# Will this change to a Trainium2 kernel pass its check?

The kernel runs 4 model parts in a row (deberta, fastc, griffin, zamba) on the 8 cores of one Trainium2 chip. It is written with Tile and Bass and kept as a source tree under src/, which a build step joins into one file. The check builds it, runs it in the instruction-level simulator with the race detector on, and compares the outputs with a reference. The source before the change passes.

## The change

~~~diff
--- a/src/deberta/attention.py
+++ b/src/deberta/attention.py
@@ -1,11 +1,16 @@
 from src.common import heads
 from src.common.norm import begin_rows
+from src.deberta import qkv
 from src.deberta.config import H, HALVES, T
-def attend(k, n):
+def attend(k, n, ws):
     pair = lambda name: (k[name + "0"], k[name + "1"])
     bias = k["cols0"][:, 12:18]
     counts = [n]
     def between(h):
+        if h == 2:
+            counts.append(qkv.queries(k, counts[-1], 1, ws, 7))
+        if h == 3:
+            k.nc.tensor.wait_ge(k.dve, counts[-1][2])
         if h == 8:
             counts.append(heads.scale(k, counts[-1], 0, H, 0, k["mix"], T))
         if h == 10:
--- a/src/deberta/qkv.py
+++ b/src/deberta/qkv.py
@@ -48,7 +48,7 @@
         nc.vector.tensor_tensor(out=k[f"keys_own{half}"][:], in0=ps, in1=bias, op=ALU.add).then_inc(k.dve, 1)
         done[(k.dve, v + 2 + half)] = [k[f"keys_own{half}"][:]]
     return p + 3, a, v + 3, g
-def queries(k, n, half, ws):
+def queries(k, n, half, ws, bank):
     p, a, v, g = n
     nc, b8 = k.nc, k["stat"][:, 56:62]
     if half == 0:
@@ -56,7 +56,7 @@
         v += 1
         nc.vector.wait_ge(k.dve, v)
     half_ready(k, WQ, half)
-    ps = by_feature(k, ws.view(FIRST + WQ, C, D), half, 0, T, 4 + half)
+    ps = by_feature(k, ws.view(FIRST + WQ, C, D), half, 0, T, bank)
     bias = b8[:, 3 * half : 3 * half + 3].unsqueeze(2).to_broadcast([128, 3, T])
     nc.vector.wait_ge(k.pe, p + 1)
     for odd in range(2):
--- a/src/deberta/sections.py
+++ b/src/deberta/sections.py
@@ -23,9 +23,8 @@
         n = build_consts(k)
         n = qkv.turn_x(k, n)
         n = qkv.keys(k, n, ws, done)
-        n = qkv.queries(k, n, 0, ws)
+        n = qkv.queries(k, n, 0, ws, 4)
         n = qkv.values(k, n, ws, done)
-        n = qkv.queries(k, n, 1, ws)
         close(k, done, n, "ident twice rev ones ones32 half cols0 stat x16 xT qz vrows vrows2 w0 w1 w2 banks0 banks1 banks2 banks3")
     for half in range(2):
         gather(k, k[f"keys{half}"][:], k[f"keys_own{half}"][:], "R p m t -> S p R m t")
@@ -37,7 +36,7 @@
             load.load_bias(k, j)
         for i in range(3, 12):
             ws.load(i, loads[i], done)
-        n = attention.attend(k, (0, 0, 0, 0))
+        n = attention.attend(k, (0, 0, 0, 0), ws)
         n = ffn.project(k, n, ws)
         f_plan.load_behind_deberta(k, ws, done, n)
         load_rows(k, k["vrows2"], g_load.rows(k) + z_load.rows(k), k.got[3])
@@ -46,6 +45,6 @@
         n = ffn.normed(k, n)
         n = f_load.turn_small(k, n)
         n = ffn.ffn(k, n, ws)
-        close(k, done, n, plan.MAIN + " " + f_plan.PREPARED + " ident rev ones half cols0 stat banks0 banks1 banks2 banks3")
+        close(k, done, n, plan.MAIN + " xT " + f_plan.PREPARED + " ident rev ones half cols0 stat banks0 banks1 banks2 banks3")
     return signal(k, [k[name] for name in "pos0 pos1 pos2 pos3 row_bo row_bdown row_gm row_bm".split()])
 
--- a/src/fastc/plan.py
+++ b/src/fastc/plan.py
@@ -51,6 +51,7 @@
     return out
 def load_behind_deberta(k, ws, done, n):
     nc, parts = k.nc, loads(k.ins)
+    nc.sync.wait_ge(k.pe, 1)
     for i in range(3):
         ws.load(FIRST + i, parts[i], done)
     nc.sync.wait_ge(k.pe, n[0])
~~~

## Review

The diff moves the second call of qkv.queries from the first section into attention.attend and passes it bank 7. From src/deberta/qkv.py, which the diff edits: which semaphores does queries wait on and increment, which tiles does it read and write, and how is its bank used?

~~~text
$ cat -n src/deberta/qkv.py | sed -n '1,80p'
1	from concourse import mybir
2	from src.deberta.config import C, D, EDGE, FIRST, OWN, T, WK, WQ, WV
3	ALU = mybir.AluOpType
4	VECTORS = 54
5	def turn_x(k, n):
6	    p, a, v, g = n
7	    nc, ps = k.nc, k.bank16(7)[:, 0 : C * T]
8	    nc.tensor.wait_ge(k.pool, g)
9	    nc.tensor.wait_ge(k.got[0], 48)
10	    for c in range(C):
11	        mm = nc.tensor.transpose(ps[:, c * T : c * T + T], k["x16"][0:T, c * 128 : c * 128 + 128], k["ident"][0:T, 0:T])
12	    mm.then_inc(k.pe, 1)
13	    nc.vector.wait_ge(k.pe, p + 1)
14	    nc.vector.tensor_copy(out=k["xT"][:], in_=ps.rearrange("p (c t) -> p c t", t=T)).then_inc(k.dve, 1)
15	    return p + 1, a, v + 1, g
16	def turn_vectors(k, p):
17	    nc, cols = k.nc, k.bank16(6)[:, 0:VECTORS]
18	    nc.tensor.wait_ge(k.got[1], 96)
19	    nc.tensor.transpose(cols, k["vrows"][0:VECTORS, :], k["ident"][0:VECTORS, 0:VECTORS]).then_inc(k.pe, 1)
20	    nc.vector.wait_ge(k.pe, p + 1)
21	    nc.vector.tensor_copy(out=k["cols0"][:, 0:VECTORS], in_=cols).then_inc(k.dve, 1)
22	def by_feature(k, w, half, lo, n, bank):
23	    ps = k.bank(bank)[:, 0 : 3 * n].rearrange("p (m t) -> p m t", t=n)
24	    for m in range(3):
25	        for c in range(C):
26	            f = (3 * half + m) * 128
27	            mm = k.nc.tensor.matmul(ps[:, m, :], lhsT=w[:, c, f : f + 128], rhs=k["xT"][:, c, lo : lo + n], start=c == 0, stop=c == C - 1)
28	    mm.then_inc(k.pe, 1)
29	    return ps
30	def half_ready(k, load, half):
31	    k.nc.tensor.wait_ge(k.got[8 + 2 * load + half], 16)
32	def load(k, ws, load, half, src):
33	    f = slice(384 * half, 384 * half + 384)
34	    dst = ws.view(FIRST + load, C, D)[:, :, f]
35	    k.nc.sync.dma_start(out=dst, in_=src[:, f].rearrange("(c p) n -> p c n", p=128)).then_inc(k.got[8 + 2 * load + half], 16)
36	def keys(k, n, ws, done):
37	    p, a, v, g = n
38	    nc = k.nc
39	    nc.tensor.wait_ge(k.dve, v)
40	    for half in range(2):
41	        half_ready(k, WK, half)
42	        ps = by_feature(k, ws.view(FIRST + WK, C, D), half, EDGE, OWN, half)
43	        if half == 0:
44	            turn_vectors(k, p + 1)
45	            nc.vector.wait_ge(k.dve, v + 1)
46	        bias = k["cols0"][:, 3 * half : 3 * half + 3].unsqueeze(2).to_broadcast([128, 3, OWN])
47	        nc.vector.wait_ge(k.pe, p + 1 + 2 * half)
48	        nc.vector.tensor_tensor(out=k[f"keys_own{half}"][:], in0=ps, in1=bias, op=ALU.add).then_inc(k.dve, 1)
49	        done[(k.dve, v + 2 + half)] = [k[f"keys_own{half}"][:]]
50	    return p + 3, a, v + 3, g
51	def queries(k, n, half, ws):
52	    p, a, v, g = n
53	    nc, b8 = k.nc, k["stat"][:, 56:62]
54	    if half == 0:
55	        nc.vector.tensor_scalar(out=b8, in0=k["cols0"][:, 6:12], scalar1=0.125, scalar2=None, op0=ALU.mult).then_inc(k.dve, 1)
56	        v += 1
57	        nc.vector.wait_ge(k.dve, v)
58	    half_ready(k, WQ, half)
59	    ps = by_feature(k, ws.view(FIRST + WQ, C, D), half, 0, T, 4 + half)
60	    bias = b8[:, 3 * half : 3 * half + 3].unsqueeze(2).to_broadcast([128, 3, T])
61	    nc.vector.wait_ge(k.pe, p + 1)
62	    for odd in range(2):
63	        rows, first = slice(64 * odd, 64 * odd + 64), 6 * half + odd
64	        out = k["qz"][rows, first : first + 5 : 2, :]
65	        nc.vector.scalar_tensor_tensor(out=out, in0=ps[rows, :, ::-1], scalar=0.125, in1=bias[rows], op0=ALU.mult, op1=ALU.add).then_inc(k.dve, 1)
66	    return p + 1, a, v + 2, g
67	def values(k, n, ws, done):
68	    p, a, v, g = n
69	    nc, w = k.nc, ws.view(FIRST + WV, C, D)
70	    for half in range(2):
71	        f, ps = slice(384 * half, 384 * half + 384), k.bank(2 + half)[0:OWN, 0:384]
72	        half_ready(k, WV, half)
73	        for c in range(C):
74	            mm = nc.tensor.matmul(ps, lhsT=k["xT"][:, c, EDGE : EDGE + OWN], rhs=w[:, c, f], start=c == 0, stop=c == C - 1)
75	        mm.then_inc(k.pe, 1)
76	        nc.scalar.wait_ge(k.pe, p + 1 + half)
77	        nc.scalar.copy(out=k[f"values_own{half}"][0:OWN, :], in_=ps).then_inc(k.act, 1)
78	        done[(k.act, a + 1 + half)] = [k[f"values_own{half}"][:]]
79	    return p + 2, a + 2, v, g
~~~

qkv.py showed queries at lines 51-66: half 1 waits for a k.got semaphore, multiplies xT into a bank with one k.pe increment, reads stat columns 59:62 on the vector engine and writes qz planes with two k.dve increments. From the diff's hunk in src/deberta/attention.py: which counts does between carry?

~~~text
$ cat -n src/deberta/attention.py | sed -n '1,60p'
1	from src.common import heads
2	from src.common.norm import begin_rows
3	from src.deberta.config import H, HALVES, T
4	def attend(k, n):
5	    pair = lambda name: (k[name + "0"], k[name + "1"])
6	    bias = k["cols0"][:, 12:18]
7	    counts = [n]
8	    def between(h):
9	        if h == 8:
10	            counts.append(heads.scale(k, counts[-1], 0, H, 0, k["mix"], T))
11	        if h == 10:
12	            counts.append(heads.turn_back(k, counts[-1], H, 0, k["mix"], k["mixT"], k["rev"], bias, T))
13	    def pos(h):
14	        if h in (3, 6, 9):
15	            k.nc.vector.wait_ge(k.got[4 + h // 3], 48)
16	        return k[f"pos{h // 3}"][0:T, h % 3, :]
17	    heads.attend(k, 0, H, pair("keys"), pair("values"), k["qz"], pair("p"), pair("pt"), pair("s"), pos, T, between)
18	    for i, (lo, w) in enumerate(HALVES):
19	        begin_rows(k, k.bank(i)[0:T, 0:w], k["x16"][0:T, lo : lo + w], k["row_bo"][:, lo : lo + w], k["ident"])
20	    n = heads.scale(k, counts[-1], 0, H, 1, k["mix"], T)
21	    return heads.turn_back(k, n, H, 1, k["mix"], k["mixT"], k["rev"], bias, T)
~~~

The call of queries in qkv.py is now reached from attention.attend, and the diff's hunks in src/deberta/sections.py remove it from the first section. From those hunks: which section closes with which tiles, and what stands between the former and the new place of the call?

~~~text
$ cat -n src/deberta/sections.py | sed -n '1,60p'
1	from src.common.consts import build_consts
2	from src.common.exchange import gather, signal
3	from src.common.section import close, section
4	from src.common.vectors import load_rows
5	from src.deberta import attention, ffn, load, plan, qkv
6	from src.fastc import load as f_load
7	from src.fastc import plan as f_plan
8	from src.griffin import load as g_load
9	from src.zamba import load as z_load
10	def run(k, ws):
11	    nc, loads = k.nc, plan.loads(k.ins)
12	    with section(k, "d_keys") as done:
13	        w = [k.ins["deberta_w_" + name] for name in "kqv"]
14	        qkv.load(k, ws, 0, 0, w[0])
15	        k.pid_act, k.pid_sp = nc.scalar.partition_id(), nc.sync.partition_id()
16	        load.load_rows(k, done)
17	        nc.sync.wait_ge(k.got[0], 48)
18	        for i, half in ((0, 1), (1, 0), (2, 0), (2, 1), (1, 1)):
19	            qkv.load(k, ws, i, half, w[i])
20	        load.load_bias(k, 0)
21	        done[(k.got[4], 48)] = [k["pos0"][:]]
22	        f_load.load_small(k, done)
23	        n = build_consts(k)
24	        n = qkv.turn_x(k, n)
25	        n = qkv.keys(k, n, ws, done)
26	        n = qkv.queries(k, n, 0, ws)
27	        n = qkv.values(k, n, ws, done)
28	        n = qkv.queries(k, n, 1, ws)
29	        close(k, done, n, "ident twice rev ones ones32 half cols0 stat x16 xT qz vrows vrows2 w0 w1 w2 banks0 banks1 banks2 banks3")
30	    for half in range(2):
31	        gather(k, k[f"keys{half}"][:], k[f"keys_own{half}"][:], "R p m t -> S p R m t")
32	    for half in range(2):
33	        gather(k, k[f"values{half}"][:], k[f"values_own{half}"][0:96, :], "R (c i) f -> S (R i) c f", c=6)
34	    with section(k, "d_main") as done:
35	        nc.sync.wait_ge(k.scored, 1)
36	        for j in range(1, 4):
37	            load.load_bias(k, j)
38	        for i in range(3, 12):
39	            ws.load(i, loads[i], done)
40	        n = attention.attend(k, (0, 0, 0, 0))
41	        n = ffn.project(k, n, ws)
42	        f_plan.load_behind_deberta(k, ws, done, n)
43	        load_rows(k, k["vrows2"], g_load.rows(k) + z_load.rows(k), k.got[3])
44	        z_load.load_small(k, k.got[3])
45	        done[(k.got[3], 16 * 27)] = [k[name][:] for name in ("vrows2", "z_wdt", "z_heads")]
46	        n = ffn.normed(k, n)
47	        n = f_load.turn_small(k, n)
48	        n = ffn.ffn(k, n, ws)
49	        close(k, done, n, plan.MAIN + " " + f_plan.PREPARED + " ident rev ones half cols0 stat banks0 banks1 banks2 banks3")
50	    return signal(k, [k[name] for name in "pos0 pos1 pos2 pos3 row_bo row_bdown row_gm row_bm".split()])
~~~

attention.py showed counts starting at the n given, and heads.attend called at line 17 with between; sections.py showed d_main starting from zeros after d_keys closes. From line 17: how does heads.attend order between(h) with its own counts, and which banks are in use when h is 2 and 3?

~~~text
$ cat -n src/common/heads.py | sed -n '1,80p'
1	from concourse import mybir
2	ALU = mybir.AluOpType
3	ACT = mybir.ActivationFunctionType
4	E = 64
5	N = 96
6	B = 6
7	def attend(k, q, heads, keys, values, qz, p, pt, neg, pos, T, between):
8	    nc, st = k.nc, k["stat"]
9	    per = heads // 2
10	    psum = lambda h: k.ps[h % 2][0:T, :].rearrange("p (r x) -> p r x", x=128)[:, :, 0:N]
11	    turned = lambda h: k.bank16(4 + h % 2)[:, 0 : B * T].rearrange("p (c t) -> p c t", t=T)
12	    def score(h):
13	        m, mine = h // 2, keys[h // per]
14	        for half in range(2):
15	            r = slice(4 * half, 4 * half + 4)
16	            mm = nc.tensor.matmul(psum(h)[:, r, :], lhsT=qz[:, h, :], rhs=mine[:, r, m % (per // 2), :], start=True, stop=True)
17	        mm.then_inc(k.scored, 1)
18	    def maximum(h):
19	        top = st[0:T, h : h + 1]
20	        nc.vector.wait_ge(k.scored, q + h + 1)
21	        if pos is None:
22	            op = nc.vector.tensor_reduce(out=top, in_=psum(h), axis=mybir.AxisListType.XY, op=ALU.max, negate=True)
23	        else:
24	            by_core = lambda ap: ap.rearrange("p (r x) -> p r x", x=N)
25	            op = nc.vector.tensor_tensor_reduce(
26	                out=by_core(neg[h % 2][0:T, :]), in0=psum(h), in1=by_core(pos(h)), scale=-1.0, scalar=3e38, op0=ALU.add, op1=ALU.min, accum_out=top
27	            )
28	        op.then_inc(k.topped, 1)
29	    def exponential(h):
30	        blocks = lambda ap: ap.rearrange("p r (c i) -> p r c i", i=16)
31	        src = psum(h) if pos is None else neg[h % 2][0:T, :].rearrange("p (r x) -> p r x", x=N)
32	        out = p[h % 2][0:T, :].rearrange("p (c r i) -> p r c i", c=B, r=8)
33	        nc.scalar.wait_ge(k.topped, q + h + 1)
34	        nc.scalar.activation(
35	            out=out, in_=blocks(src), func=ACT.Exp, bias=st[0:T, h : h + 1], scale=1.0 if pos is None else -1.0, accum_out=st[0:T, 16 + h : 17 + h]
36	        ).then_inc(k.exped, 1)
37	    def turn(h):
38	        nc.tensor.wait_ge(k.exped, q + h + 1)
39	        for c in range(B):
40	            mm = nc.tensor.transpose(turned(h)[:, c, :], p[h % 2][0:T, c * 128 : c * 128 + 128], k["ident"][0:T, 0:T])
41	        mm.then_inc(k.turned, 1)
42	    def mix(h):
43	        out = k.bank(6 + h // per)[0:T, (h % per) * E : (h % per) * E + E]
44	        nc.tensor.wait_ge((k.copied0, k.copied1)[h % 2], q // 2 + h // 2 + 1)
45	        for c in range(B):
46	            mm = nc.tensor.matmul(out, lhsT=pt[h % 2][:, c, :], rhs=values[h // per][:, c, h % per * E : h % per * E + E], start=c == 0, stop=c == B - 1)
47	        mm.then_inc(k.mixed, 1)
48	    nc.scalar.preload_act_table(ACT.Exp)
49	    score(0)
50	    score(1)
51	    maximum(0)
52	    maximum(1)
53	    exponential(0)
54	    for h in range(heads):
55	        turn(h)
56	        if h + 2 < heads:
57	            score(h + 2)
58	        if h:
59	            mix(h - 1)
60	        if h % 2 == 0:
61	            nc.vector.wait_ge(k.turned, q + h + 1)
62	            nc.vector.tensor_copy(out=pt[0][:], in_=turned(h)).then_inc(k.copied0, 1)
63	        if h + 2 < heads:
64	            maximum(h + 2)
65	        if h + 1 < heads:
66	            exponential(h + 1)
67	        if h % 2:
68	            nc.scalar.wait_ge(k.turned, q + h + 1)
69	            nc.scalar.copy(out=pt[1][:], in_=turned(h)).then_inc(k.copied1, 1)
70	        between(h)
71	    mix(heads - 1)
72	def scale(k, n, q, heads, i, mix, T):
73	    p, a, v, g = n
74	    nc, st, per = k.nc, k["stat"], heads // 2
75	    by_head = lambda ap: ap.rearrange("p (h e) -> p h e", e=E)
76	    at = per * i
77	    nc.vector.wait_ge(k.exped, q + at + per)
78	    nc.vector.reciprocal(out=st[0:T, 40 + at : 40 + at + per], in_=st[0:T, 16 + at : 16 + at + per]).then_inc(k.dve, 1)
79	    nc.vector.wait_ge(k.mixed, q + at + per)
80	    nc.vector.wait_ge(k.dve, v + 1)
~~~

sections.py showed that d_keys closes at line 29 before d_main opens at line 34, with queries of half 1 now inside d_main. From the import at its line 3: what does close do with the tiles that it is given?

~~~text
$ cat -n src/common/section.py | sed -n '1,80p'
1	from contextlib import contextmanager
2	@contextmanager
3	def section(k, name):
4	    done = {}
5	    with k.tc.tile_critical(name=name, done=done):
6	        yield done
7	def close(k, done, n, names):
8	    tensors = [k[name] for name in names.split()]
9	    for sem, count in zip((k.pe, k.act, k.dve, k.pool), n):
10	        if count:
11	            done.setdefault((sem, count), []).extend(t[:] for t in tensors)
~~~

heads.py and section.py showed that score(6) is issued at h == 4, that mix uses bank 6 + h // per, and that close only fills done; whether a section clears semaphores they did not show. The hazards still open are xT bytes, the weight view of WQ, stat 56:62, qz planes, bank 7, the k.got wait across sections and the k.pe wait on sync. From xT in the diff: where is xT placed?

~~~text
$ grep -rnE 'xT\b|"stat"|"qz"|\bqz\b|semaphore|sem_clear|alloc_sem|\bFIRST\b|\bWQ\b|\.got\b =|PREPARED =|MAIN =' src
src/griffin/handover.py:8:    nc, st, y1 = k.nc, k["stat"], k["y1"][0:T, :]
src/griffin/config.py:11:FIRST = 24
src/griffin/plan.py:2:from src.griffin.config import A, B, CH, FF, FIRST, GU, KC, M, N, PART, TAPS, UD
src/griffin/plan.py:48:    return ws.slots[(FIRST + load) % len(ws.slots)][:, at : at + blocks * width].rearrange("p (c n) -> p c n", n=width)
src/deberta/config.py:10:FIRST = 0
src/deberta/config.py:11:WK, WQ, WV, WO, UP, DOWN = 0, 1, 2, 3, 4, 8
src/deberta/sections.py:29:        close(k, done, n, "ident twice rev ones ones32 half cols0 stat x16 xT qz vrows vrows2 w0 w1 w2 banks0 banks1 banks2 banks3")
src/deberta/plan.py:6:    k.place_all(LAST, [("stat", (128, 64), F32), ("y0", (128, D), BF), ("vrows", (128, 128), BF), ("vrows1", (128, 128), BF), ("vrows2", (128, 128), BF)])
src/deberta/plan.py:12:    ("xT", (128, C, T), BF),
src/deberta/plan.py:15:    ("qz", (128, H, T), BF),
src/deberta/plan.py:23:    ("mixT", (128, C, T), BF),
src/deberta/plan.py:30:MAIN = "x16 qz s0 s1 p0 p1 pt0 pt1 mix mixT norm x1T wide_gm wide_bm row_gm row_bm row_bo row_bdown hidT keys0 keys1 values0 values1 pos0 pos1 pos2 pos3 y0"
src/deberta/attention.py:12:            counts.append(heads.turn_back(k, counts[-1], H, 0, k["mix"], k["mixT"], k["rev"], bias, T))
src/deberta/attention.py:17:    heads.attend(k, 0, H, pair("keys"), pair("values"), k["qz"], pair("p"), pair("pt"), pair("s"), pos, T, between)
src/deberta/attention.py:21:    return heads.turn_back(k, n, H, 1, k["mix"], k["mixT"], k["rev"], bias, T)
src/deberta/ffn.py:4:from src.deberta.config import C, D, DOWN, EPS, FF, FIRST, HALVES, T, UP, WO
src/deberta/ffn.py:9:    w = ws.view(FIRST + WO, C, D)
src/deberta/ffn.py:14:            mm = k.nc.tensor.matmul(k.bank(i)[0:T, 0:width], lhsT=k["mixT"][:, c, :], rhs=w[:, c, lo : lo + width], start=False, stop=c == C - 1)
src/deberta/ffn.py:27:        return ws.view(FIRST + UP + h // C, C, D)[:, :, h % C * 128 : h % C * 128 + 128]
src/deberta/ffn.py:31:        return ws.view(FIRST + DOWN + h // C, C, D)[:, h % C, :]
src/deberta/qkv.py:2:from src.deberta.config import C, D, EDGE, FIRST, OWN, T, WK, WQ, WV
src/deberta/qkv.py:14:    nc.vector.tensor_copy(out=k["xT"][:], in_=ps.rearrange("p (c t) -> p c t", t=T)).then_inc(k.dve, 1)
src/deberta/qkv.py:27:            mm = k.nc.tensor.matmul(ps[:, m, :], lhsT=w[:, c, f : f + 128], rhs=k["xT"][:, c, lo : lo + n], start=c == 0, stop=c == C - 1)
src/deberta/qkv.py:34:    dst = ws.view(FIRST + load, C, D)[:, :, f]
src/deberta/qkv.py:42:        ps = by_feature(k, ws.view(FIRST + WK, C, D), half, EDGE, OWN, half)
src/deberta/qkv.py:53:    nc, b8 = k.nc, k["stat"][:, 56:62]
src/deberta/qkv.py:58:    half_ready(k, WQ, half)
src/deberta/qkv.py:59:    ps = by_feature(k, ws.view(FIRST + WQ, C, D), half, 0, T, 4 + half)
src/deberta/qkv.py:64:        out = k["qz"][rows, first : first + 5 : 2, :]
src/deberta/qkv.py:69:    nc, w = k.nc, ws.view(FIRST + WV, C, D)
src/deberta/qkv.py:74:            mm = nc.tensor.matmul(ps, lhsT=k["xT"][:, c, EDGE : EDGE + OWN], rhs=w[:, c, f], start=c == 0, stop=c == C - 1)
src/common/norm.py:11:def begin_turned(k, out, xT, row):
src/common/norm.py:14:    for c in range(xT.shape[1]):
src/common/norm.py:15:        k.nc.tensor.matmul(out[:, c * 128 : c * 128 + 128], lhsT=xT[:, c, :], rhs=k["ident"][:], start=False, stop=False)
src/common/norm.py:20:        k.nc.vector.bn_stats(out=k["stat"][0 : x.shape[0], 6 * i : 6 * i + 6], in_=x).then_inc(k.dve, 1)
src/common/norm.py:24:    nc, s = k.nc, k["stat"]
src/common/norm.py:34:    nc, s, half = k.nc, k["stat"], width // 256
src/common/norm.py:69:    nc, s = k.nc, k["stat"]
src/common/arena.py:21:        self.pe, self.act, self.dve, self.pool = (tc.alloc_semaphore("count_" + n) for n in ("pe", "act", "dve", "pool"))
src/common/arena.py:23:            setattr(self, name, tc.alloc_semaphore(name))
(83 lines in all)
~~~

The grep showed the xT placement at src/deberta/plan.py line 12, with MAIN at line 30 lacking xT, and semaphores made in src/common/arena.py. From the xT line in the plan: in what order do xT, qz, stat and the tiles of d_main follow?

~~~text
$ cat -n src/deberta/plan.py | sed -n '1,70p'
1	from src.common.arena import BF, F32, GA, GB, LAST, WORK
2	from src.deberta.config import C, D, FF, H, OWN, T
3	def place(k):
4	    k.place_all(GA, [*[(f"keys{i}", (128, 8, C // 2, OWN), BF) for i in range(2)], *[(f"values{i}", (128, C, D // 2), BF) for i in range(2)]])
5	    k.place_all(GB, [(f"pos{j}", (128, 3, D), BF) for j in range(4)] + [(n, (1, D), BF) for n in ("row_bo", "row_bdown", "row_gm", "row_bm")])
6	    k.place_all(LAST, [("stat", (128, 64), F32), ("y0", (128, D), BF), ("vrows", (128, 128), BF), ("vrows1", (128, 128), BF), ("vrows2", (128, 128), BF)])
7	    end = k.place_all(WORK, OWN_TENSORS)
8	    assert end <= LAST, end - WORK
9	    return end
10	OWN_TENSORS = [
11	    ("x16", (128, D), BF),
12	    ("xT", (128, C, T), BF),
13	    *[(f"keys_own{i}", (128, C // 2, OWN), BF) for i in range(2)],
14	    *[(f"values_own{i}", (128, D // 2), BF) for i in range(2)],
15	    ("qz", (128, H, T), BF),
16	    ("s0", (128, D), F32),
17	    ("s1", (128, D), F32),
18	    ("p0", (128, D), BF),
19	    ("p1", (128, D), BF),
20	    ("pt0", (128, C, T), BF),
21	    ("pt1", (128, C, T), BF),
22	    ("mix", (128, D), BF),
23	    ("mixT", (128, C, T), BF),
24	    ("norm", (128, D), BF),
25	    ("x1T", (128, C, T), BF),
26	    ("wide_gm", (128, D), F32),
27	    ("wide_bm", (128, D), F32),
28	    ("hidT", (128, FF // 128, T), BF),
29	]
30	MAIN = "x16 qz s0 s1 p0 p1 pt0 pt1 mix mixT norm x1T wide_gm wide_bm row_gm row_bm row_bo row_bdown hidT keys0 keys1 values0 values1 pos0 pos1 pos2 pos3 y0"
31	def loads(ins):
32	    w = lambda n: ins["deberta_w_" + n]
33	    out = [[("", 0, D, w(n)[:, :])] for n in ("k", "q", "v", "o")]
34	    out += [[("", 0, D, w("up")[:, D * j : D * j + D])] for j in range(4)]
35	    out += [[("", 0, D, w("down")[D * j : D * j + D, :])] for j in range(4)]
36	    return out
37	def columns(ins):
38	    v = lambda n: ins["deberta_" + n]
39	    return {"b_k": (0, v("b_k")), "b_q": (6, v("b_q")), "b_v": (12, v("b_v")), "g_a": (18, v("g_a")), "b_a": (24, v("b_a")), "b_up": (30, v("b_up"))}
~~~

The plan showed xT and qz listed once in OWN_TENSORS, placed in one place_all from WORK, and stat in the table placed from LAST, so overlap within a list turns on place_all. The diff also edits src/fastc/plan.py and lists PREPARED beside xT. Where are fastc's tiles placed, and what does load_behind_deberta write after its new wait on k.pe?

~~~text
$ cat -n src/fastc/plan.py | sed -n '1,75p'
1	from src.common.arena import BF, F32, GB, LAST, WORK
2	from src.fastc.config import BLOCKS, C, D, FF, FIRST, OWN, ROWS, T, TAPS
3	def place(k):
4	    k.place_all(LAST + 2560, [("rope", (128, 4, T), F32), ("rot", (128, 128), BF), ("fropein", (128, 2, 32), BF), ("frope4", (128, 2, 4, 32), BF)])
5	    k.place("f_rows", (128, 2, D), BF, LAST + 5248)
6	    k.place_all(GB, [*[(f"f_keys{i}", (128, 8, C // 2, OWN), BF) for i in range(2)], *[(f"f_values{i}", (128, BLOCKS, D // 2), BF) for i in range(2)], ("f_diag", (128, TAPS * C, 128), BF)])
7	    k.place("y1", (128, D), BF, LAST + 5248)
8	    end = k.place_all(WORK, OWN_TENSORS)
9	    assert end <= LAST, end - WORK
10	OWN_TENSORS = [
11	    ("fx", (128, D), BF),
12	    ("ftmp", (128, D), F32),
13	    ("fnorm", (128, D), BF),
14	    ("fhT", (128, C, T), BF),
15	    ("fhid", (128, FF // 128, T), BF),
16	    ("fraw", (128, 2, C, T), BF),
17	    ("ft1", (128, C, T), F32),
18	    ("ft2", (128, C, T), F32),
19	    ("f_qz", (128, 2 * C, T), BF),
20	    ("f_keys_own", (128, C, OWN), BF),
21	    ("f_values_own", (128, D), BF),
22	    ("fu", (128, C, T), BF),
23	    ("fu2", (128, C, T), BF),
24	    ("fsig", (128, C, T), F32),
25	    ("fmix", (128, D), BF),
26	    ("fmixT", (128, C, T), BF),
27	    ("wide_g", (128, D), F32),
28	    ("wide_b", (128, D), F32),
29	    ("f_p0", (128, 768), BF),
30	    ("f_p1", (128, 768), BF),
31	    ("f_pt0", (128, BLOCKS, T), BF),
32	    ("f_pt1", (128, BLOCKS, T), BF),
33	]
34	PREPARED = "vrows1 fropein frope4 cols1 rope rot"
35	FIRST_PART = "y0 fx fnorm fhT fhid fraw ft1 ft2 f_qz f_diag f_rows cols1 rope rot"
36	ATTENTION = "fx f_qz fmix fmixT wide_g wide_b f_p0 f_p1 f_pt0 f_pt1 f_keys0 f_keys1 f_values0 f_values1 f_rows cols1"
37	REST = "fx ftmp fnorm fhT fhid fu fu2 fsig wide_g wide_b y1 f_diag f_rows edge cols1"
38	def row(k, name):
39	    i = ROWS.index(name)
40	    at = 32 * (i % 3)
41	    return k["f_rows"][at : at + 1, i // 3, :]
42	def loads(ins):
43	    w = lambda n: ins["fastc_w_" + n]
44	    n = C * D
45	    out = [[("", 0, 1024, w("f1up")[:, 1024 * j : 1024 * j + 1024])] for j in range(2)]
46	    out += [[("", 0, D, w("f1down")[1024 * j : 1024 * j + 1024, :])] for j in range(2)]
47	    out += [[("", 0, D, w("q")[:, :]), ("", n, D, w("k")[:, :])], [("", 0, D, w("v")[:, :]), ("", n, D, w("o")[:, :])]]
48	    out += [[("", 0, 1024, w("pw1")[:, :])], [("", 0, D, w("pw2")[:, :])]]
49	    out += [[("", 0, 1024, w("f2up")[:, 1024 * j : 1024 * j + 1024])] for j in range(2)]
50	    out += [[("", 0, D, w("f2down")[1024 * j : 1024 * j + 1024, :])] for j in range(2)]
51	    return out
52	def load_behind_deberta(k, ws, done, n):
53	    nc, parts = k.nc, loads(k.ins)
54	    for i in range(3):
55	        ws.load(FIRST + i, parts[i], done)
56	    nc.sync.wait_ge(k.pe, n[0])
57	    ws.load(FIRST + 3, parts[3], done, 16)
58	    for j in range(2):
59	        nc.sync.wait_ge(k.upped, 6 * j + 6)
60	        ws.load(FIRST + 4 + j, parts[4 + j], done, 16)
61	def load_rest(k, ws, done):
62	    for i, part in enumerate(loads(k.ins)[6:]):
63	        ws.load(FIRST + 6 + i, part, done)
~~~

src/fastc/plan.py showed its rope tiles at LAST + 2560 and three ws.load calls of FIRST to FIRST + 2 now behind k.pe of 1. The semaphores came from src/common/arena.py lines 21-23 in the earlier grep. How many semaphores back k.got, and does place_all pack without overlap?

~~~text
$ cat -n src/common/arena.py | sed -n '1,75p'
1	from concourse import mybir
2	BF = mybir.dt.bfloat16
3	F32 = mybir.dt.float32
4	U8 = mybir.dt.uint8
5	SLOT = 9216
6	SLOTS = 12
7	RING = 0
8	CONST = RING + SLOT * SLOTS
9	GA = CONST + 4096
10	GB = GA + 24576
11	WORK = GB + 24576
12	LAST = WORK + 41312
13	END = WORK + 48896
14	class Kit:
15	    def __init__(self, tc, ins, outs, stack):
16	        self.tc, self.nc, self.ins, self.outs = tc, tc.nc, ins, outs
17	        self.base = -(-self.nc.sbuf_base // 32) * 32
18	        stack.enter_context(self.nc.sbuf_tensor("arena", [128, END], U8))
19	        self.ps = [self.nc.alloc_psum_tensor(f"banks{i}", [128, 1024], F32) for i in range(4)]
20	        self.t = {f"banks{i}": ps for i, ps in enumerate(self.ps)}
21	        self.pe, self.act, self.dve, self.pool = (tc.alloc_semaphore("count_" + n) for n in ("pe", "act", "dve", "pool"))
22	        for name in ("scored", "topped", "exped", "turned", "copied0", "copied1", "mixed", "upped", "acted"):
23	            setattr(self, name, tc.alloc_semaphore(name))
24	        self.got = [tc.alloc_semaphore(f"got{i}") for i in range(14)]
25	    def place(self, name, shape, dtype, offset):
26	        size = 4 if dtype == F32 else 2
27	        width = size
28	        for n in shape[1:]:
29	            width *= n
30	        assert offset % 32 == 0 and offset + width <= END, (name, offset, width)
31	        self.t[name] = self.nc.alloc_sbuf_tensor_at(name, list(shape), dtype, offset=self.base + offset)
32	        return self.t[name]
33	    def place_all(self, start, table):
34	        for name, shape, dtype in table:
35	            self.place(name, shape, dtype, start)
36	            width = 4 if dtype == F32 else 2
37	            for n in shape[1:]:
38	                width *= n
39	            start += -(-width // 32) * 32
40	        return start
41	    def __getitem__(self, name):
42	        return self.t[name]
43	    def bank(self, i):
44	        return self.ps[i // 2][:, (i % 2) * 512 : (i % 2) * 512 + 512]
45	    def bank16(self, i):
46	        return self.bank(i).bitcast(BF)
~~~

arena.py answered: fourteen k.got semaphores, place_all advancing past each tile, twelve slots of 9216 bytes; it showed neither slot mapping nor clearing. WQ half 1 waits on k.got[8 + 2 + 1], from qkv.py line 31 and WQ = 1. From half_ready and ws.load: who else increments or clears these semaphores, where do slots map, and where do z_wdt and z_heads lie?

~~~text
$ grep -rnE 'got\[([89]|1[0-3]|[^]]*\+)|\(load?.*"z_(wdt|heads)"|"z_wdt", \(|"z_heads", \(|slots\b|^FIRST =|clear|then_inc\(sem|def (load|view|turn_small|load_small)\(|self\.sem|tile_critical|zip\(k\.got|in k\.got' src
src/griffin/gates.py:22:    def view(x, tile):
src/griffin/config.py:11:FIRST = 24
src/griffin/plan.py:48:    return ws.slots[(FIRST + load) % len(ws.slots)][:, at : at + blocks * width].rearrange("p (c n) -> p c n", n=width)
src/deberta/config.py:10:FIRST = 0
src/deberta/attention.py:15:            k.nc.vector.wait_ge(k.got[4 + h // 3], 48)
src/deberta/load.py:23:        nc.sync.dma_start(out=k[f"pos{j}"][T - row - n : T - row, :, :], in_=src).then_inc(k.got[4 + j], 16)
src/deberta/qkv.py:31:    k.nc.tensor.wait_ge(k.got[8 + 2 * load + half], 16)
src/deberta/qkv.py:32:def load(k, ws, load, half, src):
src/deberta/qkv.py:35:    k.nc.sync.dma_start(out=dst, in_=src[:, f].rearrange("(c p) n -> p c n", p=128)).then_inc(k.got[8 + 2 * load + half], 16)
src/common/section.py:5:    with k.tc.tile_critical(name=name, done=done):
src/common/stream.py:5:        self.sem = [k.tc.alloc_semaphore(f"weights{i}") for i in range(SLOTS)]
src/common/stream.py:6:        self.slots = [k.place(f"w{i}", (128, SLOT // 2), BF, RING + SLOT * i) for i in range(SLOTS)]
src/common/stream.py:7:    def view(self, i, chunks, width):
src/common/stream.py:8:        return self.slots[i % SLOTS][:, 0 : chunks * width].rearrange("p (c n) -> p c n", n=width)
src/common/stream.py:9:    def load(self, i, parts, done, before=0):
src/common/stream.py:10:        nc, sem, slot, count = self.k.nc, self.sem[i % SLOTS], self.slots[i % SLOTS], before
src/common/stream.py:20:                nc.sync.dma_start(out=out, in_=piece).then_inc(sem, 16)
src/common/vectors.py:6:        k.nc.sync.dma_start(out=tile[row : row + n, 0:w], in_=src).then_inc(sem, 16)
src/build.py:158:def load(name):
src/fastc/config.py:11:FIRST = 12
src/fastc/load.py:9:def load_small(k, done):
src/fastc/load.py:27:def turn_small(k, n):
src/zamba/config.py:10:FIRST = 28
src/zamba/plan.py:5:    k.place_all(LAST + 5248 + 2048, [("z_wdt", (128, 16, H), BF), ("z_heads", (128, 3, H), BF)])
src/zamba/load.py:16:def load_small(k, sem):
src/zamba/load.py:17:    load = lambda out, src: k.nc.sync.dma_start(out=out, in_=src).then_inc(sem, 16)
~~~

The grep showed no clear in src/ and k.got[11] matched in qkv.py lines 31 and 35; slots follow i % SLOTS, so FIRST of 12 in fastc maps to slots 0-2, and z_wdt starts at LAST + 7296. qkv.load stays in d_keys, the wait moves to d_main. From tile_critical in section.py: where does lib/concourse define tile_critical and alloc_semaphore?

~~~text
$ grep -rnE 'def tile_critical|def alloc_semaphore|critical.*(sem|clear|reset)|(sem|clear|reset).*critical|def .*(clear|reset|free)_?\w*sem|sem_clear|range_clear' lib/concourse
(library or docs, not printed)
~~~

The grep pointed to tile_critical at lib/concourse/tile_rust.pyi line 849, alloc_semaphore at line 734 and boundary instructions at line 1127; it did not show when a section's semaphores are cleared. From tile_critical at line 849: which signature does it have?

~~~text
$ cat -n lib/concourse/tile_rust.pyi | sed -n '846,925p'
(library or docs, not printed)
~~~

The lines of tile_rust.pyi gave a stub signature of tile_critical with a done dictionary; they did not show whether a section zeroes its semaphores, so what k.got[11] reads in d_main stays open. Does the changed kernel pass the build, the race detector and the comparison?

## Verdict

1. The change moves queries for half 1 from d_keys into attention.attend in d_main, at h == 2, and from bank 5 to bank 7.
2. Queries and scores: formerly d_keys closed before d_main. Now score(6) is issued at h == 4 (heads.py 54-57), behind the tensor wait at h == 3. That wait is for k.dve of 0 + 2, the two increments of qkv.py line 65. Scores before it read planes 0-5; half 1 writes planes 6-11.
3. Bank 7: mix(h) uses bank 6 + h // per (line 43), with per = 6 for the twelve qz planes, so mix(6) comes at h == 7, after that wait. Scores use k.ps[0] and k.ps[1], turned uses banks 4 and 5.
4. Bias: stat 56:62 stays clear of attend's columns h and 16 + h; scale first runs at h == 8.
5. xT has its own bytes in OWN_TENSORS, and d_main now closes it.
6. Weights: fastc FIRST is 12, so slots 0-2 are reloaded. The sync wait for k.pe of 1 orders this behind the last matmul on w1.
7. Engine order: vector waits for k.pe at h == 2, after tensor's score(4); no cycle.
8. Weighs most, and open: k.got[11] is raised in d_keys and now waited on in d_main. Printed lines show counts restarting there, but no clear of k.got. If a section zeroes it, the kernel deadlocks. Its value likely survives, since the grep matched no clear in src/. Passing is the weighed result.

Forecast: passes.

## The check

~~~text
tile_stack_deberta_fastc_griffin_zamba.py: 46 modules, 1973 lines
Relative error of output 0 in the simulator: 3.781e-03
Relative error of output 1 in the simulator: 5.708e-03
Relative error of output 2 in the simulator: 8.386e-03
Relative error of output 3 in the simulator: 9.517e-03
1 passed
~~~

## What the pass rests on

The check passed, so the wait on k.got[11] in d_main was met, though a pass does not show why. The order worked out from heads.py lines 54-70 leaves one wait that orders score(6) behind the writes of qz planes 6-11. Without the tensor wait at h == 3 in attention.py, does the check report a race on qz?

The tensor wait for k.dve at h == 3 guards qz planes 6-11: vector writes them in queries at h == 2, and score(6), issued at h == 4, reads plane 6. Without it, turn(4) waits for k.exped, which leads back to maximum(4), and mix(2) waits for k.copied0, which leads back to the copy at h == 2. Vector issues both ahead of the qz writes, so neither orders them before score(6). The race detector should report tensor's read of qz against vector's write.

~~~diff
--- a/src/deberta/attention.py
+++ b/src/deberta/attention.py
@@ -9,8 +9,6 @@
     def between(h):
         if h == 2:
             counts.append(qkv.queries(k, counts[-1], 1, ws, 7))
-        if h == 3:
-            k.nc.tensor.wait_ge(k.dve, counts[-1][2])
         if h == 8:
             counts.append(heads.scale(k, counts[-1], 0, H, 0, k["mix"], T))
         if h == 10:
~~~

The build should succeed and the simulator should stop with a RaceCondition in the race detector on qz, between vector's scalar_tensor_tensor write in queries and tensor's matmul read in score(6).

~~~text
tile_stack_deberta_fastc_griffin_zamba.py: 46 modules, 1971 lines
E   concourse.bass_interp.WorkerRaceCondition: Worker process crashed during simulation: 1 (exit code 1), 3 (exit code 1), 4 (exit code 1), 5 (exit code 1), 6 (exit code 1), 7 (exit code 1), 8 (exit code 1)
E   Worker 1 raised bass_rust.RaceCondition: Single-core race (core 0)
E   READ(timed_kernel/qz_139) without proper synchronization with prior op WRITE(timed_kernel/qz_139) which is DVE instruction #27, but this READ is only synchronized with DVE instructions through #26.
E   Prior Instruction I-598 : DVE TensorScalarPtr wait:S[count_pe]>=8 out=[dt.bfloat16@timed_kernel/qz_139_set+624:[[1248, 64], [208, 3], [1, 104]]] in=[dt.float32@banks3_set+615:[[1024, 64], [104, 3], [-1, 104]], 0.125, dt.float32@timed_kernel/stat_128_set+59:[[64, 64], [1, 3], [0, 104]]] op0=AluOpType.mult reverse0=False op1=AluOpType.add reverse1=False apply_transpose=False is_tensor_scalar_addr=False is_scalar_tensor_tensor=True is_tensor_tensor_scan=False negate_second_output=False  update:S[count_dve]++1 layer=timed_kernel
E   Current Instruction I-629 :  PE Matmult wait:S[DMAHOSTGEN2_88]>=16 out=[dt.float32@banks0_set:[[1024, 104], [128, 4], [1, 96]]] in=[dt.bfloat16@timed_kernel/keys1_117_set:[[2304, 128], [288, 4], [1, 96]], dt.bfloat16@timed_kernel/qz_139_set+624:[[1248, 128], [1, 104]]] start_tensor_calc=True stop_tensor_calc=True tile_size=(128, 128) tile_position=(0, 0)  layer=timed_kernel
E   Prior WRITE AP: PhysicalAccessPattern(ap=[[1248, 64], [208, 3], [1, 104]], offset=624, dtype=dt.bfloat16, dynamic_ap_info=None, memref='timed_kernel/qz_139', memsetref='timed_kernel/qz_139_set', shape_register=None, bass_ap=None)
E   Current READ AP: PhysicalAccessPattern(ap=[[1248, 128], [1, 104]], offset=624, dtype=dt.bfloat16, dynamic_ap_info=None, memref='timed_kernel/qz_139', memsetref='timed_kernel/qz_139_set', shape_register=None, bass_ap=None)
E   Shadow view of prior WRITE:356
E   Shadow view of current READ:368
E   Prior Instruction Traceback:
E     File "test_sim_stack_deberta_fastc_griffin_zamba.py", line 1161, in test_tile_stack_deberta_fastc_griffin_zamba
E       _rtest()
E     File "test_sim_stack_deberta_fastc_griffin_zamba.py", line 867, in test_tile_stack_deberta_fastc_griffin_zamba
E       _ret = tile_stack_deberta_fastc_griffin_zamba_kernel(tc, ins, outs)
E     File "src/main.py:11, in tile_stack_deberta_fastc_griffin_zamba_kernel
E       schedule__run(tc, ins, outs, stack)
E     File "src/schedule.py:27, in schedule__run
E       fastc_sections__run(k, ws, deberta_sections__run(k, ws))
E     File "src/deberta/sections.py:39, in deberta_sections__run
E       n = deberta_attention__attend(k, (0, 0, 0, 0), ws)
E     File "src/deberta/attention.py:20, in deberta_attention__attend
E       common_heads__attend(k, 0, deberta_config__H, pair("keys"), pair("values"), k["qz"], pair("p"), pair("pt"), pair("s"), pos, deberta_config__T, between)
E     File "src/common/heads.py:70, in common_heads__attend
E       between(h)
E     File "src/deberta/attention.py:11, in between
E       counts.append(deberta_qkv__queries(k, counts[-1], 1, ws, 7))
E     File "src/deberta/qkv.py:65, in deberta_qkv__queries
E       nc.vector.scalar_tensor_tensor(out=out, in0=ps[rows, :, ::-1], scalar=0.125, in1=bias[rows], op0=deberta_qkv__ALU.mult, op1=deberta_qkv__ALU.add).then_inc(k.dve, 1)
E   Current Instruction Traceback:
E     File "test_sim_stack_deberta_fastc_griffin_zamba.py", line 1161, in test_tile_stack_deberta_fastc_griffin_zamba
E       _rtest()
E     File "test_sim_stack_deberta_fastc_griffin_zamba.py", line 867, in test_tile_stack_deberta_fastc_griffin_zamba
E       _ret = tile_stack_deberta_fastc_griffin_zamba_kernel(tc, ins, outs)
E     File "src/main.py:11, in tile_stack_deberta_fastc_griffin_zamba_kernel
E       schedule__run(tc, ins, outs, stack)
E     File "src/schedule.py:27, in schedule__run
E       fastc_sections__run(k, ws, deberta_sections__run(k, ws))
E     File "src/deberta/sections.py:39, in deberta_sections__run
E       n = deberta_attention__attend(k, (0, 0, 0, 0), ws)
E     File "src/deberta/attention.py:20, in deberta_attention__attend
...
E     File "src/common/heads.py:16, in score
E       mm = nc.tensor.matmul(psum(h)[:, r, :], lhsT=qz[:, h, :], rhs=mine[:, r, m % (per // 2), :], start=True, stop=True)
E   caused by RuntimeError: in instruction I-629: OpDebugInfo(OpDebugInfoData { op_name: None, tensorizer_id: None, filename: Some("tile_stack_deberta_fastc_griffin_zamba.py"), lineno: Some(323), bass_funcname: Some("common_heads__attend.<locals>.score"), kernel_name: Some("test_tile_stack_deberta_fastc_griffin_zamba:timed_kernel"), 
E   (The other workers' errors are in this exception's `raised`, and on stderr.)
1 failed
~~~

## Why

In the changed kernel, qkv.queries writes qz planes 6-11 on the vector engine at h == 2, and src/common/heads.py issues score(6), which reads plane 6 on tensor, at h == 4. Between them, src/deberta/attention.py makes tensor wait for k.dve at h == 3. With that wait removed, the run ended in a RaceCondition: the qz read was synchronized with DVE instructions through #26, while the write was #27. The runs do not isolate bank 7, xT in the close list, the sync wait on k.pe, or how the wait on k.got[11] in d_main is met. The read of plane 6 held with the write in the earlier section, whose close lists qz, and with the write in the same section and the tensor wait between; without that wait it raced.

Read before the verdict: src/deberta/qkv.py:1-80, src/deberta/attention.py:1-60, src/deberta/sections.py:1-60, src/common/heads.py:1-80, src/common/section.py:1-80, src/deberta/plan.py:1-70, src/fastc/plan.py:1-75, src/common/arena.py:1-75, lib/concourse/tile_rust.pyi:846-925.
